# Will this change to a Trainium2 kernel pass its check?

The kernel runs 3 model parts in a row (amd135, samvit, qwen05) on the 8 cores of one Trainium2 chip. It is written with Tile and Bass and kept as a source tree under src/, which a build step joins into one file. The check builds it, runs it in the instruction-level simulator with the race detector on, and compares the outputs with a reference. The source before the change passes.

## The change

~~~diff
--- a/src/amd135/ffn.py
+++ b/src/amd135/ffn.py
@@ -1,12 +1,9 @@
-from src.amd135.config import CHUNKS, EPS, FH, GROUPS
+from src.amd135.config import CHUNKS, EPS, GROUPS
 from src.common import ffn, norm
-from src.common.env import P
+from src.common.activate import Gated
 from src.common.ffn import OTHER, OWN
 from src.common.hidden import Hidden
-from src.common.matmul import HALF
-BLOCKS = FH // P
-PER = HALF // P
-ORDER = [(OWN, b) for b in range(4)] + [(OTHER, b) for b in range(BLOCKS)] + [(OWN, b) for b in range(4, BLOCKS)]
+ORDER = ((OWN, 0), (OTHER, 0), (OTHER, 1), (OWN, 1))
 def run(env, l, talk, xb, window, meanwhile):
     a, pre = env.arena, f"a{l}."
     hT, st = [a[f"{pre}h{i}T"] for i in range(2)], [a[f"{pre}fst{i}"] for i in range(2)]
@@ -21,10 +18,11 @@
     meanwhile()
     env.stream.hold(hT[OTHER][:, 0, :])
     env.stream.open(window)
-    weights = lambda b: [(env.stream.get(f"{pre}w_{n}{b // PER}"), slice(b % PER * P, (b % PER + 1) * P)) for n in ("gate", "up")]
-    Hidden(env, pre[:-1], ORDER, weights, hT, hidT, st).run()
+    weights = lambda g: [env.stream.get(f"{pre}w_{n}{g}") for n in ("gate", "up")]
+    two = lambda n: [a[f"{pre}{n}{i}"] for i in range(2)]
+    Hidden(env, pre[:-1], ORDER, weights, Gated(env, two("silu"), two("hid"), st), hT, hidT, ((2, 3), (0, 1)), (4, 5)).run()
     env.stream.free(*(f"{pre}w_{n}{g}" for g in range(GROUPS) for n in ("gate", "up")))
     down = [env.stream.get(f"{pre}w_down{g}") for g in range(GROUPS)]
-    ffn.finish(env, talk, pre[:-1], xb, hidT, st, down, (4, 2), last=True)
+    ffn.finish(env, talk, pre[:-1], xb, hidT, down, (6, 2), last=True)
     env.stream.free(*(f"{pre}w_down{g}" for g in range(GROUPS)))
 
--- a/src/amd135/plan.py
+++ b/src/amd135/plan.py
@@ -39,8 +39,8 @@
             *(b(f"h{i}T", (P, CHUNKS, P), BF16, (ffn, qkv)[i], ffn) for i in range(2)),
             *(b(f"fst{i}", (P, 16), F32, (ffn, qkv)[i], ffn) for i in range(2)),
             *(b(f"hid{i}T", (P, FH // P, P), BF16, ffn) for i in range(2)),
-            *(b(f"bent{i}", (P, P), BF16, ffn) for i in range(2)),
-            *(b(f"{n}{i}", (P, P), F32, ffn) for n in ("gate", "diag", "wide") for i in range(2)),
+            *(b(f"silu{i}", (P, 512), BF16, ffn) for i in range(2)),
+            *(b(f"hid{i}", (P, 512), BF16, ffn) for i in range(2)),
             b("there", (P, D), F32, ffn),
             b("back", (P, D), F32, qkv, f"a{l + 1}.qkv" if l + 1 < LAYERS else "s.qkv"),
         ]
--- a/src/common/activate.py
+++ b/src/common/activate.py
@@ -1,3 +1,39 @@
+from src.common.env import ACT, ALU
+from src.common.matmul import HALF
 def ready(env, function):
     env.act.activation(env.arena["c.tiny"][:], env.consts.ones[:, :1], function)
+class Gated:
+    def __init__(self, env, silu, hid, scales):
+        self.env, self.silu, self.hid, self.scales = env, silu, hid, scales
+        self.read, self.tiles = [], [*silu, *hid, *scales]
+    def step(self, flow, k, who, g, ps, marks, hid_free):
+        silu, hid, scale = self.silu[k % 2], self.hid[k % 2], self.scales[who][:, 1:2]
+        if k >= 2:
+            flow.wait("act", self.read[k - 2][1])
+        flow.wait("act", marks[0])
+        acted = ("act", flow.mark("act", self.env.act.activation(silu[:], ps[0][:], ACT.Silu, scale=scale)))
+        if hid_free:
+            flow.wait("dve", hid_free)
+        flow.wait("dve", marks[1], acted)
+        mul = self.env.dve.scalar_tensor_tensor(out=hid[:], in0=ps[1][:], scalar=scale, in1=silu[:], op0=ALU.mult, op1=ALU.mult)
+        done = ("dve", flow.mark("dve", mul))
+        self.read.append((acted, done))
+        return done
+class Gelu:
+    def __init__(self, env, pre, hid, bias):
+        self.env, self.pre, self.hid, self.bias = env, pre, hid, bias
+        self.read, self.tiles = [], [*pre, *hid, bias]
+        self.acted = []
+    def step(self, flow, k, who, g, ps, marks, hid_free):
+        pre, hid = self.pre[k % 2], self.hid[k % 2]
+        if k >= 2:
+            flow.wait("dve", self.acted[k - 2])
+        flow.wait("dve", marks[0])
+        add = self.env.dve.tensor_tensor(out=pre[:], in0=ps[0][:], in1=self.bias[:, g * HALF : (g + 1) * HALF], op=ALU.add)
+        self.read.append((("dve", flow.mark("dve", add)),))
+        if hid_free:
+            flow.wait("act", hid_free)
+        flow.wait("act", self.read[k][0])
+        self.acted.append(("act", flow.mark("act", self.env.act.activation(hid[:], pre[:], ACT.Gelu_apprx_tanh))))
+        return self.acted[k]
 
--- a/src/common/ffn.py
+++ b/src/common/ffn.py
@@ -1,20 +1,18 @@
-from src.common.env import ACT, ALU
 from src.common.matmul import project_banks
+from src.common.order import copy_on
 from src.common.routes import WHOLE
 OWN, OTHER = 0, 1
 def share(talk, name, mine, theirs, last=False):
     talk.send(name, lambda r: [(r ^ 1, theirs, mine)], WHOLE, last=last)
     talk.wait(name, WHOLE, [theirs])
-def finish(env, talk, pre, xb, hidT, scales, weights, banks, last):
-    a, scale = env.arena, [s[:, 1:2] for s in scales]
+def finish(env, talk, pre, xb, hidT, weights, banks, last):
+    a = env.arena
     there, back = a[f"{pre}.there"], a[f"{pre}.back"]
     for engine, (cols, ps) in zip(("act", "dve"), project_banks(env, f"{pre}.ps_down", banks[OTHER], hidT[OTHER], weights)):
-        if engine == "act":
-            env.act.activation(there[:, cols], ps[:], ACT.Copy, scale=scale[OTHER])
-        else:
-            env.dve.tensor_scalar(out=there[:, cols], in0=ps[:], scalar1=scale[OTHER], scalar2=None, op0=ALU.mult)
+        copy_on(env, engine, there[:, cols], ps[:])
     share(talk, "y", there[:], back[:], last)
-    for cols, ps in project_banks(env, f"{pre}.ps_down", banks[OWN], hidT[OWN], weights):
-        env.residual.add(ps[:], cols, scale[OWN])
+    out = project_banks(env, f"{pre}.ps_down", banks[OWN], hidT[OWN], weights)
+    for cols, ps in out:
+        env.residual.add(ps[:], cols)
     env.residual.rounded([(slice(None), back)], xb, env.pool)
 
--- a/src/common/hidden.py
+++ b/src/common/hidden.py
@@ -1,63 +1,59 @@
-from src.common.env import ACT, ALU, F32, P
-from src.common.ffn import OTHER, OWN
-from src.common.matmul import accumulate
-BANKS = (0, 1, 2, 3, 6)
-LAG = 3
-SPREAD = {3: OWN, 6: OTHER}
+from src.common.env import BF16, F32, P
+from src.common.matmul import HALF, accumulate
+from src.common.order import alternate
+BLOCKS = HALF // P
 class Hidden:
-    def __init__(self, env, pre, order, weights, hT, hidT, scales):
-        self.env, self.flow, self.order, self.weights = env, env.flow, order, weights
-        self.hT, self.hidT, self.scales = hT, hidT, scales
-        two = lambda n: [env.arena[f"{pre}.{n}{i}"] for i in range(2)]
-        self.gate, self.bent, self.diag, self.wide = two("gate"), two("bent"), two("diag"), two("wide")
-        self.ps = [env.arena.banks(f"{pre}.psU", b, [P, 2, P], F32) for b in BANKS]
-        self.psS = env.arena.banks(f"{pre}.psS", 7, [P, P], F32)
-        self.products, self.acted, self.done, self.spread = [], [], [], {}
+    def __init__(self, env, pre, order, weights, activate, hT, hidT, banks, folds):
+        self.env, self.flow, self.order, self.weights, self.activate = env, env.flow, order, weights, activate
+        self.hT, self.hidT = hT, hidT
+        a, n = env.arena, len(weights(0))
+        self.ps = [[a.banks(f"{pre}.psU", b, [P, HALF], F32) for b in pair] for pair in banks]
+        self.psH = [a.banks(f"{pre}.psH", b, [P, BLOCKS, P], BF16) for b in folds]
+        assert all(len(p) == n for p in self.ps)
+        self.products, self.ready, self.folded, self.left = [], [], [], []
     def run(self):
-        env, flow, tiles, n = self.env, self.flow, {}, len(self.order)
-        ws = list({id(w): w for _, b in self.order for w, _ in self.weights(b)}.values())
+        env, tiles = self.env, {}
+        ws = [w for _, g in self.order for w in self.weights(g)]
+        flat = [t for pair in self.ps for t in pair]
         with env.tc.tile_critical(name="hidden", done=tiles):
-            flow.begin()
-            for k in range(n + LAG + 1):
-                if k < n:
-                    self._product(k)
-                if k in SPREAD:
-                    self._spread(SPREAD[k])
-                if 0 <= k - LAG < n:
-                    self._bend(k - LAG)
-                if k > LAG:
-                    self._multiply(k - LAG - 1)
-            inner = [*self.gate, *self.bent, *self.diag, *self.wide, *self.ps, self.psS]
-            pe, dve = [*self.hT, *ws, env.consts.ones, *inner], [env.consts.ident, *self.scales, self.hidT[OWN], *inner]
-            tiles.update(flow.done({"pe": pe, "act": inner, "dve": dve}))
-            last = max(k for k, (who, _) in enumerate(self.order) if who == OTHER)
-            tiles[flow.sems["dve"], self.done[last][1]] = [self.hidT[OTHER][:]]
-    def _product(self, k):
-        who, b = self.order[k]
-        ps = self.ps[k % len(BANKS)]
-        if k >= len(BANKS):
-            self.flow.wait("pe", self.done[k - len(BANKS)])
-        for i, (w, cols) in enumerate(self.weights(b)):
-            last = accumulate(self.env, ps[:, i, :], [(w[:, c, cols], self.hT[who][:, c, :]) for c in range(w.shape[1])], last=True)
-        self.products.append(("pe", self.flow.mark("pe", last)))
-    def _spread(self, who):
-        env, flow, diag = self.env, self.flow, self.diag[who]
-        scale = self.scales[who][:, 1:2]
-        made = flow.mark("dve", env.dve.tensor_scalar(out=diag[:], in0=env.consts.ident[:], scalar1=scale, scalar2=None, op0=ALU.mult))
-        flow.wait("pe", ("dve", made), *self.spread.values())
-        put = flow.mark("pe", env.pe.matmul(self.psS[:], env.consts.ones[:], diag[:], start=True, stop=True))
-        flow.wait("act", ("pe", put))
-        self.spread[who] = ("act", flow.mark("act", env.act.copy(self.wide[who][:], self.psS[:])))
-    def _bend(self, k):
-        flow, who, gate, bent = self.flow, self.order[k][0], self.gate[k % 2], self.bent[k % 2]
-        flow.wait("dve", self.products[k], self.spread[who], *self.acted[max(k - 2, 0) : max(k - 1, 0)])
-        mul = self.env.dve.tensor_tensor(out=gate[:], in0=self.ps[k % len(BANKS)][:, 0, :], in1=self.wide[who][:], op=ALU.mult)
-        scaled = ("dve", flow.mark("dve", mul))
-        flow.wait("act", scaled, *self.done[max(k - 2, 0) : max(k - 1, 0)])
-        self.acted.append(("act", flow.mark("act", self.env.act.activation(bent[:], gate[:], ACT.Silu))))
-    def _multiply(self, k):
-        flow, (who, b) = self.flow, self.order[k]
-        flow.wait("dve", self.acted[k])
-        mul = self.env.dve.tensor_tensor(out=self.hidT[who][:, b, :], in0=self.ps[k % len(BANKS)][:, 1, :], in1=self.bent[k % 2][:], op=ALU.mult)
-        self.done.append(("dve", flow.mark("dve", mul)))
+            self.flow.begin()
+            for k in range(len(self.order)):
+                self._step(k)
+            self._fold(len(self.order) - 1)
+            inner = self.activate.tiles
+            shared = [*self.hidT, *self.psH]
+            tiles.update(self.flow.done({"pe": [*self.hT, *ws, *flat, *shared, *inner, env.consts.ident], "act": [*flat, *shared, *inner], "dve": [*flat, *shared, *inner]}))
+    def _step(self, k):
+        who, g = self.order[k]
+        marks = []
+        for i, w in enumerate(self.weights(g)):
+            ps = self.ps[k % 2][i]
+            if k >= 2:
+                self.flow.wait("pe", self.activate.read[k - 2][i])
+            last = accumulate(self.env, ps[:], [(self.hT[who][:, c, :], w[:, c, :]) for c in range(w.shape[1])], last=True)
+            marks.append(("pe", self.flow.mark("pe", last)))
+            if i == 0 and k:
+                self._fold(k - 1)
+        self.products.append(marks)
+        hid_free = self.folded[k - 2] if k >= 2 else None
+        self.ready.append(self.activate.step(self.flow, k, who, g, self.ps[k % 2], marks, hid_free))
+        if k:
+            self._leave(k - 1)
+    def _fold(self, k):
+        if k >= 2:
+            self.flow.wait("pe", self.left[k - 2])
+        self.flow.wait("pe", self.ready[k])
+        hid, ps = self.activate.hid[k % 2], self.psH[k % 2]
+        for b in range(BLOCKS):
+            last = self.env.pe.transpose(ps[:, b, :], hid[:, b * P : (b + 1) * P], self.env.consts.ident[:])
+        self.folded.append(("pe", self.flow.mark("pe", last)))
+        if k == len(self.order) - 1:
+            self._leave(k)
+    def _leave(self, k):
+        who, g = self.order[k]
+        engine = alternate(k, "act", "dve")
+        self.flow.wait(engine, self.folded[k])
+        out = self.hidT[who][:, g * BLOCKS : (g + 1) * BLOCKS, :]
+        copy = self.env.act.copy if engine == "act" else self.env.dve.tensor_copy
+        self.left.append((engine, self.flow.mark(engine, copy(out, self.psH[k % 2][:]))))
 
--- a/src/common/residual.py
+++ b/src/common/residual.py
@@ -2,9 +2,8 @@
 class Residual:
     def __init__(self, env, x):
         self.env, self.x, self.due = env, x, None
-    def add(self, term, cols=slice(None), scale=1.0):
-        x = self.x[:, cols]
-        self.env.dve.scalar_tensor_tensor(out=x, in0=term, scalar=scale, in1=x, op0=ALU.mult, op1=ALU.add)
+    def add(self, term, cols=slice(None)):
+        self.env.dve.tensor_tensor(out=self.x[:, cols], in0=term, in1=self.x[:, cols], op=ALU.add)
     def rounded(self, terms, xb, engine):
         x = self.x
         for cols, t in terms:
--- a/src/samvit/early.py
+++ b/src/samvit/early.py
@@ -39,7 +39,7 @@
                     last = env.pe.matmul(ps[:, i, :], w[g][:, c, b * P : (b + 1) * P], self.rows[:, c, :], start=c == 0, stop=c == CHUNKS - 1)
             return last
         self._by_rank("early_up", products, [ps, self.rows, *w])
-        bias = env.columns["e"].some("b_own", BLOCKS).unsqueeze(2).broadcast_to([P, BLOCKS, SEQS])
+        bias = env.columns["e"].some("b_up", BLOCKS).unsqueeze(2).broadcast_to([P, BLOCKS, SEQS])
         env.dve.tensor_tensor(out=self.pre[:], in0=ps[:], in1=bias, op=ALU.add)
         env.act.activation(self.hid[:], self.pre[:], ACT.Gelu_apprx_tanh)
     def down(self):
--- a/src/samvit/ffn.py
+++ b/src/samvit/ffn.py
@@ -1,23 +1,21 @@
 from src.common import ffn, handover, norm
-from src.common.env import ACT, ALU, F32, P
+from src.common.env import ACT, ALU, BF16, F32, P
 from src.common.ffn import OTHER, OWN
 from src.common.matmul import HALF, accumulate, column_groups
-from src.samvit.config import D, EPS, FH, GROUPS
-BLOCKS, PER = FH // P, HALF // P
-ALONE = 4
-UNITS = [(who, b) for who in ((OWN,), (OTHER,)) for b in range(ALONE)] + [((OWN, OTHER), b) for b in range(ALONE, BLOCKS)]
-BANKS, LAST_BANKS = (5, 6, 7), (7, 7, 6, 6)
+from src.samvit.config import D, EPS, GROUPS
+ORDER = ((OWN, 0), (OWN, 1), (OTHER, 0), (OTHER, 1), (OTHER, 2), (OWN, 2))
+BLOCKS = HALF // P
+BANKS = (7, 7, 6, 6)
 class Ffn:
     def __init__(self, env, talk):
         self.env, self.talk, a = env, talk, env.arena
-        self.hT, self.hidT = [a["s.n2.hT"], a["s.other.hT"]], a["s.hidT"]
+        self.hT, self.hidT = [a["s.n2.hT"], a["s.other.hT"]], [a[f"s.hid{i}T"] for i in range(2)]
+        self.pre, self.hid = ([a[f"s.{n}{i}"] for i in range(count)] for n, count in (("pre", 2), ("hid", 3)))
         self.there, self.back = a["s.there"], a["s.back"]
-        self.sums, self.out = {}, 0
+        self.ps, self.sums, self.out = {}, {}, 0
     def do(self, pieces):
         for p in pieces.split():
-            first, _, last = p[1:].partition("-")
-            for i in range(int(first), int(last or first) + 1):
-                getattr(self, p[0])(i)
+            getattr(self, p[0])(int(p[1:]))
     def norm(self):
         env, col = self.env, lambda n: lambda c: self.env.columns["s"].col(n, c)
         norm.ln_features(env, "s.n2", env.arena["x"], col("g_m"), col("b_m"), EPS, (4, 5))
@@ -25,22 +23,30 @@
         env, x = self.env, self.env.arena["x"]
         ffn.share(self.talk, "hT", self.hT[OWN][:], self.hT[OTHER][:])
         env.pool.tensor_tensor(out=x[:], in0=x[:], in1=env.arena["s.b_down"][:], op=ALU.add)
-    def U(self, k):
-        who, b = UNITS[k]
-        w, cols = self.env.stream.get(f"s.w_up{b // PER}"), slice(b % PER * P, (b % PER + 1) * P)
-        ps = self.env.arena.banks("s.psU", BANKS[k % len(BANKS)], [P, len(who), P], F32)
-        for i, one in enumerate(who):
-            accumulate(self.env, ps[:, i, :], [(w[:, c, cols], self.hT[one][:, c, :]) for c in range(w.shape[1])])
-        out = self.hidT[:, b, who[0] : who[-1] + 1, :]
-        self.env.act.activation(out, ps[:], ACT.Gelu_apprx_tanh, bias=self.env.columns["e"].col("b_up", b))
-        if k == len(UNITS) - 1:
+    def P(self, k):
+        who, g = ORDER[k]
+        w, ps = self.env.stream.get(f"s.w_up{g}"), self.env.arena.banks("s.psU", 6 + k % 2, [P, HALF], F32)
+        accumulate(self.env, ps[:], [(self.hT[who][:, c, :], w[:, c, :]) for c in range(w.shape[1])])
+        self.ps[k] = ps
+        if k == len(ORDER) - 1:
             self.env.stream.free(*(f"s.w_up{i}" for i in range(GROUPS)))
+    def A(self, k):
+        g, pre = ORDER[k][1], self.pre[k % 2]
+        bias = self.env.arena["s.b_up"][:, g * HALF : (g + 1) * HALF]
+        self.env.dve.tensor_tensor(out=pre[:], in0=self.ps[k][:], in1=bias, op=ALU.add)
+        self.env.act.activation(self.hid[k % 3][:], pre[:], ACT.Gelu_apprx_tanh)
+    def F(self, k):
+        who, g = ORDER[k]
+        ps = self.env.arena.banks("s.psH", 5, [P, BLOCKS, P], BF16)
+        for b in range(BLOCKS):
+            self.env.pe.transpose(ps[:, b, :], self.hid[k % 3][:, b * P : (b + 1) * P], self.env.consts.ident[:])
+        self.env.act.copy(self.hidT[who][:, g * BLOCKS : (g + 1) * BLOCKS, :], ps[:])
     def D(self, i):
         env, who = self.env, (OTHER, OWN)[i // 2]
         lo, hi = column_groups(D)[i % 2]
-        ps = env.arena.banks("s.ps_down", LAST_BANKS[i], [P, hi - lo], F32)
+        ps, hidT = env.arena.banks("s.ps_down", BANKS[i], [P, hi - lo], F32), self.hidT[who]
         w = [env.stream.get(f"s.w_down{g}") for g in range(GROUPS)]
-        accumulate(env, ps[:], [(self.hidT[:, b, who, :], w[b // PER][:, b % PER, lo:hi]) for b in range(BLOCKS)])
+        accumulate(env, ps[:], [(hidT[:, c, :], w[c // BLOCKS][:, c % BLOCKS, lo:hi]) for c in range(hidT.shape[1])])
         self.sums[i] = ps
         if len(self.sums) == 4:
             env.stream.free(*(f"s.w_down{g}" for g in range(GROUPS)))
@@ -56,6 +62,6 @@
     def E(self, i):
         a, cols = self.env.arena, slice(*column_groups(D)[i])
         y = a["s.y"][:, cols]
-        self.env.pool.tensor_tensor(out=y, in0=self.back[:, cols], in1=a["x"][:, cols], op=ALU.add)
+        self.env.dve.tensor_tensor(out=y, in0=self.back[:, cols], in1=a["x"][:, cols], op=ALU.add)
         handover.rows_to_root(self.talk, f"y1.{i}", y, a[f"s.yall{i}"])
 
--- a/src/samvit/plan.py
+++ b/src/samvit/plan.py
@@ -11,10 +11,11 @@
     qkv, attn, merge, ffn = STAGES
     return [
         *columns.buffers("s", LOADED, TURNED, ffn),
-        *columns.buffers("eb", "a0.qkv", TURNED, HIDDEN),
+        *columns.buffers("eb", "a0.qkv", TURNED, ffn),
         *_early(),
-        b("b_rows", (1, 5 * D), BF16, LOADED, "a0.ffn"),
+        b("b_rows", (1, 5 * D + FH), BF16, LOADED, "a0.ffn"),
         *(b(f"b_{n}", (P, D), BF16, "a0.ffn", last) for n, last in (("q", qkv), ("k", qkv), ("v", qkv), ("o", merge), ("down", ffn))),
+        b("b_up", (P, FH), BF16, "a0.ffn", HIDDEN),
         b("table", (32, HEADS, 480), BF16, "setup", "a0.qkv"),
         b("flips", (32, 4, 32), BF16, "a0.qkv"),
         b("bias", (P, HEADS, 2, P), BF16, "a0.qkv", attn),
@@ -33,7 +34,9 @@
         *(b(f"pT{i}", (P, 4, P), BF16, attn) for i in range(2)),
         *(x for n, s in (("n1", qkv), ("n2", ffn)) for x in (b(n + ".xn", (P, D), BF16, s), b(n + ".hT", (P, CHUNKS, P), BF16, s, "q.out" if n == "n2" else s), b(n + ".stats", (P, 16), F32, s))),
         b("other.hT", (P, CHUNKS, P), BF16, qkv, HIDDEN),
-        b("hidT", (P, FH // P, 2, P), BF16, ffn, DOWN),
+        *(b(f"hid{i}T", (P, FH // P, P), BF16, ffn, DOWN) for i in range(2)),
+        *(b(f"pre{i}", (P, 512), F32, ffn, HIDDEN) for i in range(2)),
+        *(b(f"hid{i}", (P, 512), BF16, ffn, HIDDEN) for i in range(3)),
         b("there", (P, D), F32, HIDDEN, "q.out"),
         b("back", (P, D), F32, qkv, DOWN),
     ]
--- a/src/samvit/setup.py
+++ b/src/samvit/setup.py
@@ -11,12 +11,11 @@
     for n, tile, cols in _biases(env):
         env.pool.dma_start(out=env.arena["s.b_rows"][:, cols], in_=env.ins[f"{KEY}_b_{n}"].unsqueeze(0))
 def own_columns(env):
-    rows = vector_rows(env.ins[f"{KEY}_b_up"])
-    own = rows[bass.ds(env.rank_on_sp // 2 * BLOCKS, BLOCKS), :]
-    env.columns["e"] = Columns(env, "eb", [("b_own", own), ("b_up", rows)], env.sp)
+    rows = vector_rows(env.ins[f"{KEY}_b_up"])[bass.ds(env.rank_on_sp // 2 * BLOCKS, BLOCKS), :]
+    env.columns["e"] = Columns(env, "eb", [("b_up", rows)], env.sp)
 def _biases(env):
     c = 0
-    for n in ("k", "v", "q", "o", "down"):
+    for n in ("k", "v", "q", "o", "up", "down"):
         tile = env.arena[f"s.b_{n}"]
         yield n, tile, slice(c, c + tile.shape[1])
         c += tile.shape[1]
--- a/src/schedule.py
+++ b/src/schedule.py
@@ -32,8 +32,8 @@
 from src.samvit.ffn import Ffn
 STAGES = ["setup", *amd_plan.STAGES, *sam_plan.STAGES, *qwen_plan.STAGES]
 LIMIT = 206 * 1024
-FILL = dict(norm="U12-13", turn="U14-15", scores="D1", part1="C1", part3="D0", mix="C0")
-FILL |= dict(gather="D2 D3 C2 C3 E0 E1")
+FILL = dict(norm="A4 P5", products="A5 F3", turn="F4", turned="F5", scores="D1", part1="C1", part3="D0", mix="C0")
+FILL |= dict(gather="D3 D2 C3 E1 C2 E0")
 BY_HAND = {ENG.PE, ENG.Activation, ENG.DVE, ENG.SP, ENG.Pool}
 def prepare(env, sbuf, psum):
     bufs = [Buf("x", (P, D), F32, "setup", "q.merge"), *consts.buffers(STAGES[-1]), *root.buffers("setup", STAGES[-1])]
@@ -105,17 +105,18 @@
         sam_merge.add_bias(env)
         sam_attention.run(env)
         sam_merge.run(env, sam["merge"])
-        env.stream.open(sam["early"], thin=True)
         ffn, early = Ffn(env, talk), Early(env, talk)
         early.pick_residual()
         ffn.norm()
         early.give_rows(a["s.n2.hT"][:])
         ffn.share()
         early.give_residual()
-        ffn.do("U0-3")
+        env.stream.open(sam["early"], thin=True)
+        ffn.do("P0 A0 P1")
         early.up()
+        ffn.do("F0 A1")
         early.down()
-        ffn.do("U4-11")
+        ffn.do("P2 F1 A2 P3 F2 A3 P4")
         talk.arrive_at_root([handover.rows_at_root(a["a.yall"], "y0")])
         early.arrive(qwen_inputs.residual(env))
         fill = lambda slot: ffn.do(FILL.get(slot, ""))
~~~

## Review

The diff rewrites src/common/hidden.py around flow.wait, flow.mark and flow.done, and drops the scale argument of Residual.add. Where are Flow, Residual.add callers, Gelu, Gated, Hidden, copy_on, alternate, project_banks and ffn.finish defined or used in src/?

~~~text
$ grep -rnE 'class Flow|Flow\(|residual\.add|Gelu|Gated|Hidden\(|def copy_on|def alternate|def project_banks|def accumulate|ffn\.finish|\.finish\(|def banks|import .*Hidden|HALF\b' src
src/samvit/merge.py:13:    ready(env, ACT.Gelu_apprx_tanh)
src/samvit/merge.py:19:        env.residual.add(ps[:], cols)
src/samvit/early.py:44:        env.act.activation(self.hid[:], self.pre[:], ACT.Gelu_apprx_tanh)
src/samvit/ffn.py:4:from src.common.matmul import HALF, accumulate, column_groups
src/samvit/ffn.py:6:BLOCKS, PER = FH // P, HALF // P
src/samvit/ffn.py:35:        self.env.act.activation(out, ps[:], ACT.Gelu_apprx_tanh, bias=self.env.columns["e"].col("b_up", b))
src/samvit/ffn.py:53:            self.env.residual.add(self.sums[i][:], cols)
src/samvit/loads.py:3:from src.common.matmul import HALF
src/samvit/loads.py:9:    group = lambda g: slice(g * HALF, (g + 1) * HALF)
src/schedule.py:44:    env.flow = Flow(env, "flow")
src/common/arena.py:54:    def banks(self, name, first, shape, dtype):
src/common/flow.py:1:class Flow:
src/common/order.py:5:def alternate(i, first, second):
src/common/order.py:7:def copy_on(env, which, out, in_):
src/common/ffn.py:18:        env.residual.add(ps[:], cols, scale[OWN])
src/common/matmul.py:2:HALF = 512
src/common/matmul.py:3:def accumulate(env, out, pairs, last=False):
src/common/matmul.py:7:    return [(c, min(c + HALF, width)) for c in range(0, width, HALF)]
src/common/matmul.py:12:def project_banks(env, name, bank, hT, weights):
src/amd135/attention.py:94:                    self.finish(UNITS[u - 1][0])
src/amd135/attention.py:96:        self.finish(0)
src/amd135/ffn.py:5:from src.common.hidden import Hidden
src/amd135/ffn.py:6:from src.common.matmul import HALF
src/amd135/ffn.py:8:PER = HALF // P
src/amd135/ffn.py:25:    Hidden(env, pre[:-1], ORDER, weights, hT, hidT, st).run()
src/amd135/ffn.py:28:    ffn.finish(env, talk, pre[:-1], xb, hidT, st, down, (4, 2), last=True)
src/amd135/loads.py:2:from src.common.matmul import HALF
src/amd135/loads.py:7:    group = lambda g: slice(g * HALF, (g + 1) * HALF)
src/amd135/qkv.py:6:from src.common.matmul import HALF, accumulate
src/amd135/qkv.py:29:    ps, zero = env.arena.banks("a0.psW", 4, [P, HALF], F32), env.arena["c.zero"]
~~~

The grep showed Flow in src/common/flow.py from line 1, built once at src/schedule.py:44, accumulate and project_banks in src/common/matmul.py, banks at src/common/arena.py:54; no caller printed keeps the old scale argument outside src/common/ffn.py:18, which the diff rewrites. How do wait, mark, begin and done count and order in Flow?

~~~text
$ cat -n src/common/flow.py | sed -n '1,60p'
1	class Flow:
2	    def __init__(self, env, name):
3	        self.env = env
4	        self.engines = {"pe": env.pe, "act": env.act, "dve": env.dve}
5	        self.sems = {n: env.tc.alloc_semaphore(f"{name}_{n}") for n in self.engines}
6	        self.begin()
7	    def begin(self):
8	        self.count = dict.fromkeys(self.engines, 0)
9	        self.seen = {n: dict.fromkeys(self.engines, 0) for n in self.engines}
10	    def mark(self, engine, ins):
11	        ins.then_inc(self.sems[engine], 1)
12	        self.count[engine] += 1
13	        return self.count[engine]
14	    def wait(self, engine, *marks):
15	        for other, count in marks:
16	            if other != engine and count > self.seen[engine][other]:
17	                self.engines[engine].wait_ge(self.sems[other], count)
18	                self.seen[engine][other] = count
19	    def follow(self, engine, ins):
20	        count = self.mark(engine, ins)
21	        self.engines[engine].wait_ge(self.sems[engine], count)
22	    def done(self, tiles):
23	        return {(self.sems[e], self.count[e]): [t[:] for t in ts] for e, ts in tiles.items()}
~~~

The first grep pointed to src/amd135/ffn.py:5-28 as the caller of Hidden and of ffn.finish. In which order do lines before Hidden read hT and the fst tiles and open the stream, and which tiles carry the row scale that Gated now reads in the flow?

~~~text
$ cat -n src/amd135/ffn.py | sed -n '1,32p'
1	from src.amd135.config import CHUNKS, EPS, FH, GROUPS
2	from src.common import ffn, norm
3	from src.common.env import P
4	from src.common.ffn import OTHER, OWN
5	from src.common.hidden import Hidden
6	from src.common.matmul import HALF
7	BLOCKS = FH // P
8	PER = HALF // P
9	ORDER = [(OWN, b) for b in range(4)] + [(OTHER, b) for b in range(BLOCKS)] + [(OWN, b) for b in range(4, BLOCKS)]
10	def run(env, l, talk, xb, window, meanwhile):
11	    a, pre = env.arena, f"a{l}."
12	    hT, st = [a[f"{pre}h{i}T"] for i in range(2)], [a[f"{pre}fst{i}"] for i in range(2)]
13	    hidT = [a[f"{pre}hid{i}T"] for i in range(2)]
14	    xm = a[pre + "xm"]
15	    norm.rms_squares(env, xm, a[pre + "junk"], st[OWN])
16	    norm.rms_features(env, pre + "psT", xm, hT[OWN], lambda c: env.columns["am"].col("g_m", l * CHUNKS + c), (4, 5))
17	    ffn.share(talk, "hT", hT[OWN][:], hT[OTHER][:])
18	    norm.rms_scale(env, st[OWN], EPS)
19	    ffn.share(talk, "st", st[OWN][:, 0:2], st[OTHER][:, 0:2])
20	    env.residual.settle()
21	    meanwhile()
22	    env.stream.hold(hT[OTHER][:, 0, :])
23	    env.stream.open(window)
24	    weights = lambda b: [(env.stream.get(f"{pre}w_{n}{b // PER}"), slice(b % PER * P, (b % PER + 1) * P)) for n in ("gate", "up")]
25	    Hidden(env, pre[:-1], ORDER, weights, hT, hidT, st).run()
26	    env.stream.free(*(f"{pre}w_{n}{g}" for g in range(GROUPS) for n in ("gate", "up")))
27	    down = [env.stream.get(f"{pre}w_down{g}") for g in range(GROUPS)]
28	    ffn.finish(env, talk, pre[:-1], xb, hidT, st, down, (4, 2), last=True)
29	    env.stream.free(*(f"{pre}w_down{g}" for g in range(GROUPS)))
~~~

The first grep pointed to src/schedule.py:44 for Flow, and the diff changes FILL and the order of stream.open and the Ffn letters in that file. Who runs FILL slots, in which order are P, A, F, D, C and E now issued, and which calls lie between them?

~~~text
$ cat -n src/schedule.py | sed -n '30,109p'
30	from src.samvit.config import D as SAM_D
31	from src.samvit.early import Early
32	from src.samvit.ffn import Ffn
33	STAGES = ["setup", *amd_plan.STAGES, *sam_plan.STAGES, *qwen_plan.STAGES]
34	LIMIT = 206 * 1024
35	FILL = dict(norm="U12-13", turn="U14-15", scores="D1", part1="C1", part3="D0", mix="C0")
36	FILL |= dict(gather="D2 D3 C2 C3 E0 E1")
37	BY_HAND = {ENG.PE, ENG.Activation, ENG.DVE, ENG.SP, ENG.Pool}
38	def prepare(env, sbuf, psum):
39	    bufs = [Buf("x", (P, D), F32, "setup", "q.merge"), *consts.buffers(STAGES[-1]), *root.buffers("setup", STAGES[-1])]
40	    bufs += [*amd_plan.buffers(), *sam_plan.buffers(), *qwen_plan.buffers()]
41	    env.arena = a = Arena(sbuf, psum, bufs, STAGES, LIMIT)
42	    env.stream = Stream(env, a.top, LIMIT - a.top)
43	    env.exchange = Exchange(env)
44	    env.flow = Flow(env, "flow")
45	def run(env):
46	    a = env.arena
47	    env.consts = consts.Consts(env)
48	    for i in range(2):
49	        env.sp.dma_start(out=a[f"a0.x{i}"][:], in_=env.ins["amd135_x"][i * P : (i + 1) * P, :])
50	    amd_setup.inputs(env)
51	    amd, sam, qwen = windows.plan(env)
52	    env.stream.open(amd[0]["first"][:1])
53	    amd_setup.later_inputs(env)
54	    env.stream.open(amd[0]["first"][1:])
55	    env.consts.parity(env)
56	    amd_qkv.warm(env, 10)
57	    env.columns["a"].turn(5)
58	    env.rank_on_sp = env.sp.partition_id()
59	    amd_setup.own_rows(env)
60	    sam_setup.own_columns(env)
61	    env.residual = Residual(env, a["x"])
62	    env.residual.restart(a["a0.xb"][:])
63	    amd_layer(env, 0, amd[0], a["a1.xb"], first_extras)
64	    amd_layer(env, 1, amd[1], a["a.y"], second_extras)
65	    sam_and_qwen(env, sam, qwen)
66	def first_extras(env, stage):
67	    if stage == "sends":
68	        sam_setup.flips(env)
69	        amd_setup.masks(env)
70	    elif stage == "arrivals":
71	        sam_setup.position_bias(env)
72	        amd_setup.tables(env, "own")
73	        env.residual.settle()
74	    elif stage == "attention":
75	        sam_setup.inputs(env)
76	    elif stage == "hidden":
77	        sam_setup.repeat_rows(env)
78	def second_extras(env, stage):
79	    if stage == "arrivals":
80	        env.columns["s"].turn(5)
81	        env.columns["e"].turn(5)
82	    elif stage == "attention":
83	        qwen_setup.inputs(env)
84	def amd_layer(env, l, window, out, extras):
85	    partner = ("n1T", "nst1") if l else ()
86	    targets = [env.arena[f"a{l}.{n}"] for n in (*partner, "v", "qT", "kT", "mixed", "h1T", "fst1", "back")]
87	    with env.exchange.open(targets, (*(("n", "nst") if l else ()), "k", "v", "q", "mix", "hT", "st", "y")) as talk:
88	        values = amd_qkv.run(env, l, talk, lambda: extras(env, "sends"))
89	        extras(env, "arrivals")
90	        env.stream.hold(values[:, 0, :])
91	        env.stream.open(window["attention"])
92	        extras(env, "attention")
93	        amd_attention.run(env, l, talk)
94	        amd_merge.run(env, l, window["merge"])
95	        amd_ffn.run(env, l, talk, out, window["hidden"], lambda: extras(env, "hidden"))
96	def sam_and_qwen(env, sam, qwen):
97	    a = env.arena
98	    names = ("s.kT1", "s.v1", "s.other.hT", "s.back", "a.yall", "s.yall0", "s.yall1", "e.rows", "e.res", "e.parts", "q.all", "q.parts")
99	    sends = ("k", "v", "hT", "y", "y0", "rows", "res", "eparts", "y1.0", "y1.1", "all", "parts")
100	    with env.exchange.open([a[n] for n in names], sends) as talk:
101	        y0 = lambda: handover.rows_to_root(talk, "y0", a["a.y"][:], a["a.yall"])
102	        sam_qkv.run(env, talk, a["a.y"], sam["start"], y0, lambda: qwen_setup.turn_cache(env))
103	        env.stream.hold(a["s.v1"][:, :P])
104	        env.stream.open(sam["attention"])
105	        sam_merge.add_bias(env)
106	        sam_attention.run(env)
107	        sam_merge.run(env, sam["merge"])
108	        env.stream.open(sam["early"], thin=True)
109	        ffn, early = Ffn(env, talk), Early(env, talk)
~~~

Flow answered: wait skips waits on its own engine (flow.py:16) and begin sets counts to zero; amd135/ffn.py:15-19 writes both fst tiles. schedule.py:30-109 did not show the FILL reader. Hazards so far: PSUM banks 5-7 shared with Qwen through FILL, b_up/hid lifetimes, order of E1 and E0 sends, Hidden's waits. Where do the slots run?

~~~text
$ cat -n src/schedule.py | sed -n '108,165p'
108	        env.stream.open(sam["early"], thin=True)
109	        ffn, early = Ffn(env, talk), Early(env, talk)
110	        early.pick_residual()
111	        ffn.norm()
112	        early.give_rows(a["s.n2.hT"][:])
113	        ffn.share()
114	        early.give_residual()
115	        ffn.do("U0-3")
116	        early.up()
117	        early.down()
118	        ffn.do("U4-11")
119	        talk.arrive_at_root([handover.rows_at_root(a["a.yall"], "y0")])
120	        early.arrive(qwen_inputs.residual(env))
121	        fill = lambda slot: ffn.do(FILL.get(slot, ""))
122	        first = qwen_qkv.run(env, fill)
123	        env.stream.open(qwen["input"], first)
124	        env.stream.open(qwen["later"])
125	        qwen_attention.run(env, fill)
126	        qwen_merge.run(env, talk, fill)
127	        env.stream.hold(a["q.all"][:, 0, :].bitcast(BF16))
128	        handover.store(env, a["a.y"][:], a["a.yall"], env.outs[0])
129	        qwen_ffn.run(env)
130	        qwen_output.send(env, talk)
131	        talk.arrive_at_root([handover.rows_at_root(a[f"s.yall{i}"], f"y1.{i}") for i in range(2)])
132	        for i, (lo, hi) in enumerate(column_groups(SAM_D)):
133	            handover.store(env, a["s.y"][:, lo:hi], a[f"s.yall{i}"], env.outs[1][:, lo:hi])
134	        qwen_output.run(env, talk)
~~~

schedule.py:121-126 answered where the slots run: fill goes into qwen_qkv.run, qwen_attention.run and qwen_merge.run. F of k=3 feeds nothing before the slots products, turn and turned, so their order and banks decide. Following the call at line 122: where does qwen05/qkv.py call each slot, and which PSUM banks and tiles surround it?

~~~text
$ cat -n src/qwen05/qkv.py | sed -n '1,75p'
1	from src.common.env import ALU, F32, P
2	from src.common.matmul import accumulate
3	from src.qwen05.config import CHUNKS, E, G, KV, MINE, half
4	from src.qwen05.inputs import normed
5	def run(env, fill):
6	    a = env.arena
7	    hT, qk = a["q.hT"], a["q.qk"]
8	    first = normed(env, "g_a", hT[:], lambda: fill("norm"))
9	    wq, wk, wv = (env.stream.get(f"q.w_{n}") for n in "qkv")
10	    ps = a.banks("q.psQ", 2, [P, G + 1, MINE], F32)
11	    for g in range(G):
12	        for k in range(KV):
13	            cols = slice(E * (G * k + g), E * (G * k + g + 1))
14	            accumulate(env, ps[half(k), g, :], [(wq[:, c, cols], hT[:, c, :]) for c in range(CHUNKS)])
15	    accumulate(env, ps[:, G, :], [(wk[:, c, :], hT[:, c, :]) for c in range(CHUNKS)])
16	    psv = a.banks("q.psV", 3, [MINE, P], F32)
17	    accumulate(env, psv[:], [(hT[:, c, :], wv[:, c, :]) for c in range(CHUNKS)])
18	    fill("products")
19	    env.stream.free("q.w_q", "q.w_k", "q.w_v")
20	    bias = env.columns["q"].some("b_qk", G + 1)
21	    env.dve.tensor_tensor(out=qk[:], in0=ps[:], in1=bias.unsqueeze(2).broadcast_to([P, G + 1, MINE]), op=ALU.add)
22	    env.dve.tensor_tensor(out=a["q.vn"][:], in0=psv[:], in1=a["q.b_v"][:], op=ALU.add)
23	    _turn(env, fill)
24	    return first
25	def _turn(env, fill):
26	    a = env.arena
27	    qk, qkb, t = a["q.qk"], a["q.qkb"], a["q.qkt"]
28	    env.act.copy(qkb[:], qk[:])
29	    ps = a.banks("q.psR", 0, [P, G + 1, MINE], F32)
30	    env.pe.matmul(ps[:].rearrange("p g b -> p (g b)"), a["q.turn"][:], qkb[:].rearrange("p g b -> p (g b)"), start=True, stop=True)
31	    fill("turn")
32	    cos, sin = env.columns["q"].col("cos", 0), env.columns["q"].col("sin", 0)
33	    env.dve.tensor_scalar(out=t[:], in0=ps[:], scalar1=sin, scalar2=None, op0=ALU.mult)
34	    out = a["q.qT"][:, :, :G].rearrange("p b g -> p g b")
35	    env.dve.scalar_tensor_tensor(out=out, in0=qk[:, :G, :], scalar=cos, in1=t[:, :G, :], op0=ALU.mult, op1=ALU.add)
36	    env.dve.scalar_tensor_tensor(out=a["q.kn"][:], in0=qk[:, G, :], scalar=cos, in1=t[:, G, :], op0=ALU.mult, op1=ALU.add)
~~~

qwen05/qkv.py:8, 18 and 31 place A4 P5 under norm, A5 F3 under products, F4 under turn, while psQ holds bank 2, psV bank 3 and psR bank 0; the slot turned is not in this file. The diff gives D2 and D3 bank 6 both, and P 6 and 7. What does banks in src/common/arena.py do when two names hold a bank?

~~~text
$ cat -n src/common/arena.py | sed -n '1,75p'
1	from dataclasses import dataclass
2	from src.common.env import BANK, BF16
3	ALIGN, BURST = 32, 256
4	SMALL = 1536
5	def aligned(n, size):
6	    a = BURST if size >= BURST else ALIGN
7	    return -(-n // a) * a
8	@dataclass(frozen=True)
9	class Buf:
10	    name: str
11	    shape: tuple
12	    dtype: object
13	    first: str
14	    last: str
15	    @property
16	    def bytes(self):
17	        n = 2 if self.dtype == BF16 else 4
18	        for d in self.shape[1:]:
19	            n *= d
20	        return aligned(n, n)
21	def place(bufs, stages):
22	    at = {s: i for i, s in enumerate(stages)}
23	    end = lambda b: at[b.last] + (b.bytes <= SMALL)
24	    done, offsets = [], {}
25	    for b in sorted(bufs, key=lambda b: -b.bytes):
26	        lo, hi = at[b.first], end(b)
27	        assert lo <= hi, b
28	        alive = sorted((offsets[o.name], o.bytes) for o in done if at[o.first] <= hi and lo <= end(o))
29	        start = 0
30	        for o, size in alive:
31	            if start + b.bytes <= o:
32	                break
33	            start = max(start, aligned(o + size, b.bytes))
34	        assert b.name not in offsets, b.name
35	        offsets[b.name] = start
36	        done.append(b)
37	    return offsets, aligned(max(offsets[b.name] + b.bytes for b in bufs), BURST)
38	class Arena:
39	    def __init__(self, sbuf, psum, bufs, stages, limit):
40	        self.sbuf, self.psum = sbuf, psum
41	        self.bufs = {b.name: b for b in bufs}
42	        self.offsets, self.top = place(bufs, stages)
43	        self.limit = limit
44	        self.tiles = {}
45	        self.count = 0
46	    def __getitem__(self, name):
47	        if name not in self.tiles:
48	            b = self.bufs[name]
49	            self.tiles[name] = self.sbuf.tile(list(b.shape), b.dtype, name=name.replace(".", "_"), offset=self.offsets[name])
50	        return self.tiles[name]
51	    def at(self, name, shape, dtype, offset):
52	        assert offset >= self.top, (name, offset, self.top)
53	        return self.sbuf.tile(list(shape), dtype, name=name.replace(".", "_"), offset=offset)
54	    def banks(self, name, first, shape, dtype):
55	        self.count += 1
56	        return self.psum.tile(list(shape), dtype, name=f"{name.replace('.', '_')}_{self.count}", offset=first * BANK)
~~~

arena.py:54-56 answered: each call of banks makes a new psum tile at an offset of first times BANK, with no bookkeeping in those lines about an older tile there. Following schedule.py:125: where does qwen05/attention.py run the slots turned (F5, bank 5), scores, part1 and part3, inside or outside a tile_critical, and on which banks?

~~~text
$ cat -n src/qwen05/attention.py | sed -n '1,80p'
1	from src.common.activate import ready
2	from src.common.env import ACT, ALU, BF16, F32, P
3	from src.qwen05.config import BLOCKS, E, G, KV, MINE, PAST, SCALE, group, half
4	COMBOS = [(b, k) for b in range(MINE) for k in range(KV)]
5	PART = 512
6	PARTS = PAST // PART
7	def run(env, fill):
8	    st, axis = env.arena["q.st"], env.axis
9	    s, new = _scores(env, fill)
10	    least, sums, inv = st[:, 26:27], st[:, 30:35], st[:, 36:37]
11	    env.dve.tensor_scalar(out=least, in0=st[:, 25:26], scalar1=-SCALE, scalar2=None, op0=ALU.mult)
12	    for n in range(PARTS):
13	        cols = slice(n * PART, (n + 1) * PART)
14	        env.act.activation(env.arena["q.probs"][:, cols], s[n][:], ACT.Exp, scale=SCALE, bias=least, accum_out=sums[:, n : n + 1])
15	        if n % 2 == 0:
16	            turned = env.arena.banks("q.psP", 6, [P, BLOCKS // 2, MINE * KV, 32], BF16)
17	        _turn(env, n, turned)
18	        if n == 0:
19	            env.act.activation(sums[:, 4:5], new[:], ACT.Exp, scale=SCALE, bias=least)
20	            _new_token(env, sums[:, 4:5])
21	        if n % 2:
22	            _leave(env, n // 2, turned)
23	        fill(f"part{n}")
24	    env.dve.reduce_sum(out=st[:, 35:36], in_=sums, axis=axis.X)
25	    env.dve.reciprocal(out=inv, in_=st[:, 35:36])
26	    env.dve.tensor_scalar(out=env.arena["q.invE"][:], in0=env.arena["q.places"][:], scalar1=inv, scalar2=None, op0=ALU.mult)
27	    _mix(env, fill)
28	def _scores(env, fill):
29	    a, st, axis = env.arena, env.arena["q.st"], env.axis
30	    qT, kT, kn = a["q.qT"], a["q.kT"], a["q.kn"]
31	    new = a.banks("q.Sn", 4, [P, 1], F32)
32	    for b, k in COMBOS:
33	        env.pe.matmul(new[group(b, k), :], qT[half(k), b, :], kn[half(k), b : b + 1], start=True, stop=True)
34	    top, s = st[:, 20:25], []
35	    env.dve.tensor_copy(out=top[:, 4:5], in_=new[:])
36	    for n in range(PARTS):
37	        cols = slice(n * PART, (n + 1) * PART)
38	        s.append(a.banks("q.S", n, [P, PART], F32))
39	        for b, k in COMBOS:
40	            env.pe.matmul(s[n][group(b, k), :], qT[half(k), b, :], kT[half(k), b, cols], start=True, stop=True)
41	        if n == 0:
42	            fill("turned")
43	        env.dve.reduce_max(out=top[:, n : n + 1], in_=s[n][:], axis=axis.X)
44	    ready(env, ACT.Exp)
45	    fill("scores")
46	    env.dve.reduce_max(out=st[:, 25:26], in_=top, axis=axis.X)
47	    return s, new
48	def _turn(env, n, turned):
49	    per = PART // P
50	    for i in range(per):
51	        block = n * per + i
52	        out = turned[:, block % (BLOCKS // 2)].rearrange("p c g -> p (c g)")
53	        env.pe.transpose(out, env.arena["q.probs"][:, block * P : (block + 1) * P], env.consts.ident[:])
54	def _new_token(env, p):
55	    a = env.arena
56	    env.dve.tensor_scalar(out=a["q.pn"][:], in0=a["q.mine"][:], scalar1=p, scalar2=None, op0=ALU.mult)
57	    ps = a.banks("q.psPn", 5, [MINE, P], BF16)
58	    env.pe.transpose(ps[:], a["q.pn"][:], env.consts.ident[:])
59	    env.dve.tensor_copy(out=a["q.pnT"][:], in_=ps[:])
60	def _leave(env, h, turned):
61	    blocks = slice(h * BLOCKS // 2, (h + 1) * BLOCKS // 2)
62	    env.dve.tensor_copy(out=env.arena["q.pT"][:, blocks], in_=turned[:, :, :, :G])
63	def _mix(env, fill):
64	    a, v = env.arena, env.stream.get("q.v")
65	    pT, vn = a["q.pT"], a["q.vn"]
66	    rows = a["q.pnT"][:].rearrange("t (b k g) -> t k b g", b=MINE, k=KV)
67	    o = a.banks("q.O", 5, [P, MINE, G], F32)
68	    for k in range(KV):
69	        env.pe.matmul(o[half(k)], vn[:, half(k)], rows[:, k, :, :G], start=True, stop=False, skip_group_check=True)
70	    for n in range(BLOCKS):
71	        for b, k in COMBOS:
72	            last = n == BLOCKS - 1
73	            env.pe.matmul(o[half(k), b, :], v[:, b, k, n * E : (n + 1) * E], pT[:, n, KV * b + k, :], start=False, stop=last, skip_group_check=True)
74	        if n == BLOCKS // 2:
75	            _spread(env)
76	    fill("mix")
77	    inv = a["q.invF"][:].rearrange("p (b g) -> p b g", b=MINE)
78	    env.dve.tensor_tensor(out=a["q.mixT"][:], in0=o[:], in1=inv, op=ALU.mult)
79	def _spread(env):
80	    a = env.arena
~~~

attention.py:42, 45 and 23 answered: turned, scores, part1 and part3 run outside any tile_critical, and psPn and O use bank 5 only after F5 at line 42. Open: P1 and P4 stay unread in banks 7 and 6 across early and normed, and HIDDEN bounds s.hid, s.pre and s.b_up. Which banks and stages lie there?

~~~text
$ grep -rnE 'banks\(env, f?"[esq]|banks\(f?"[esq]\.|banks\(self|banks\(pre|banks\(f"\{|banks\(n|^HIDDEN|^[A-Z, ]*HIDDEN.* = |^STAGES|^LOADED|^[A-Z, ]*DOWN = |fill\("(norm|gather)|tile_critical' src
src/qwen05/output.py:18:    ps = a.banks("q.psY", 0, [SEQS, CHUNKS, P], BF16)
src/qwen05/inputs.py:10:    ps = a.banks("q.psN", 1, [P, CHUNKS, MINE], F32)
src/qwen05/setup.py:47:            ps = a.banks("q.psK", 4 + (2 * b + h) % 2, [P, half, P], BF16)
src/qwen05/merge.py:10:    ps = a.banks("q.psO", 0, [P, CHUNKS, MINE], F32)
src/qwen05/merge.py:15:    normed(env, "g_m", row[:, :HALF_ROW].bitcast(BF16).rearrange("p (c b) -> p c b", b=MINE), lambda: fill("norm2"))
src/qwen05/merge.py:18:    fill("gather")
src/qwen05/plan.py:5:LOADED, CACHED = "a1.qkv", "s.qkv"
src/qwen05/plan.py:6:STAGES = ["q.in", "q.qkv", "q.attn", "q.merge", "q.ffn", "q.out"]
src/qwen05/attention.py:16:            turned = env.arena.banks("q.psP", 6, [P, BLOCKS // 2, MINE * KV, 32], BF16)
src/qwen05/attention.py:31:    new = a.banks("q.Sn", 4, [P, 1], F32)
src/qwen05/attention.py:38:        s.append(a.banks("q.S", n, [P, PART], F32))
src/qwen05/attention.py:57:    ps = a.banks("q.psPn", 5, [MINE, P], BF16)
src/qwen05/attention.py:67:    o = a.banks("q.O", 5, [P, MINE, G], F32)
src/qwen05/attention.py:81:    ps = a.banks("q.psI", 4, [P, MINE * G], F32)
src/qwen05/ffn.py:11:        ps[n] = a.banks(f"q.ps_{n}", 2 + i, [P, FC, SEQS], F32)
src/qwen05/ffn.py:21:    out = a.banks("q.ps_down", 4, [P, CHUNKS, SEQS], F32)
src/qwen05/qkv.py:8:    first = normed(env, "g_a", hT[:], lambda: fill("norm"))
src/qwen05/qkv.py:10:    ps = a.banks("q.psQ", 2, [P, G + 1, MINE], F32)
src/qwen05/qkv.py:16:    psv = a.banks("q.psV", 3, [MINE, P], F32)
src/qwen05/qkv.py:29:    ps = a.banks("q.psR", 0, [P, G + 1, MINE], F32)
src/samvit/setup.py:42:            ps = a.banks("s.psB", k, [P, 4, P], F32)
src/samvit/merge.py:16:    out = project_banks(env, "s.ps_o", 0, mixT, [env.stream.get("s.w_o")])
src/samvit/early.py:19:        self.psX = env.arena.banks("e.psX", 1, [P, CHUNKS, SEQS], F32)
src/samvit/early.py:34:        ps = env.arena.banks("e.psE", 0, [P, BLOCKS, SEQS], F32)
src/samvit/early.py:48:        ps = env.arena.banks("e.psD", 0, [P, CHUNKS, SEQS], F32)
src/samvit/early.py:61:        with self.env.tc.tile_critical(name=name, done={(sem, 1): [t[:] for t in tiles]}):
src/samvit/plan.py:6:STAGES = ["s.qkv", "s.attn", "s.merge", "s.ffn"]
src/samvit/plan.py:7:LOADED, TURNED = "a0.attn", "a1.qkv"
src/samvit/plan.py:8:HIDDEN, DOWN = "q.attn", "q.merge"
src/samvit/attention.py:18:        self.s = [[a.banks("s.S", 2 * k + i, [P, 2, P], F32) for i in range(2)] for k in range(2)]
src/samvit/attention.py:19:        self.psP = [a.banks("s.psP", 4 + k, [P, 4, P], BF16) for k in range(2)]
src/samvit/attention.py:20:        self.o = a.banks("s.O", 6, [P, HEADS, E], F32)
src/samvit/ffn.py:31:        ps = self.env.arena.banks("s.psU", BANKS[k % len(BANKS)], [P, len(who), P], F32)
src/samvit/ffn.py:41:        ps = env.arena.banks("s.ps_down", LAST_BANKS[i], [P, hi - lo], F32)
src/samvit/qkv.py:29:    ps = env.arena.banks(f"s.ps_{n}", bank, [P, D], F32)
src/schedule.py:33:STAGES = ["setup", *amd_plan.STAGES, *sam_plan.STAGES, *qwen_plan.STAGES]
src/common/transpose.py:4:    ps = env.arena.banks(name, bank, [P, len(blocks), P], BF16)
src/common/chain.py:24:        with self.env.tc.tile_critical(name=name, done=done):
src/common/arena.py:54:    def banks(self, name, first, shape, dtype):
src/common/stream.py:63:        with env.tc.tile_critical(name=f"load{self.count}", done={(sem, LANDED * len(pieces)): [tile[:]]}):
(54 lines in all)
~~~

The list answered for banks and stages: early uses 0 and 1, normed 1, qkv 2, 3, 0, so P1, P4, P5 and F3-F4 stand alone in 5-7; samvit/plan.py:8 sets HIDDEN to q.attn, covering F5. Following the diff's E1 before E0: how do send and arrive_at_root order and count names?

~~~text
$ grep -rnE 'def |sems?\b|wait_ge|then_inc|queue|names|order|assert|last|for ' src/common/exchange.py
8:def transfers(rank, to, lanes, dst, src, end):
10:    assert rows % PORT == 0, (src.shape, lanes)
11:    for i, e in enumerate(lanes):
13:        for k in range(rows // PORT):
20:    def __init__(self, env, cc, names):
22:        self.arrive = dict(zip(names, cc.sems))
23:        self.local, self.spread = cc.sems[len(names) :]
25:    def send(self, name, moves, width=PAIR, last=False):
27:        for rank, places in arms(self.env):
28:            out = [self._transfers(name, rank, to, places[to], width, dst, src) for to, dst, src in moves(rank)]
29:            for k in range(0, len(out), TARGETS):
30:                self.cc.remote_dma_fused([t for ts in out[k : k + TARGETS] for t in ts], local_sem=self.local)
31:            if last:
33:    def arrive_at_root(self, waits, last=False):
34:        for rank, _ in arms(self.env):
35:            if last:
37:            for name, count, acquire in waits if rank == 0 else []:
39:    def _wait_for_reads(self, rank):
40:        done = [(width, src) for moves, width in self.sent for _, _, src in moves(rank)]
42:            self.cc.wait_inc(self.local, sum(w for w, _ in done), acquire_for_writing=[s for _, s in done], block_collective=True)
43:    def _transfers(self, name, rank, to, at, width, dst, src):
44:        end = lambda ap: bass.Dst(ap, rid=at.rid, pnc=at.pnc, write_sem=self.arrive[name].sem)
46:    def gather(self, name, dst, src, pattern):
48:        n = cc.remote_dma_broadcast_einops(dst, src, remote_sem=self.arrive[name], repeat=pattern, local_sem=self.spread)
51:    def wait(self, name, n, acquire):
54:    def __init__(self, env):
57:    def open(self, outs, names):
58:        args = dict(replica_groups=GROUP, sems=len(names) + 2, shared_outs=[o[:] for o in outs], alternate_barrier_sems=True)
60:            yield Talk(self.env, cc, names)
~~~

exchange.py:22, 44 and 51 answered: each name has an own arrival semaphore, so y1.1 before y1.0 mixes no counts; local is waited at lines 39-42 as a sum. Open is the b_up path: the diff puts up before down in _biases and widens b_rows. Do inputs and repeat_rows in src/samvit/setup.py keep slices and banks right?

~~~text
$ cat -n src/samvit/setup.py | sed -n '1,60p'
1	from concourse import bass
2	from src.common import root
3	from src.common.columns import Columns, vector_rows
4	from src.common.env import ALU, F32, P
5	from src.common.order import alternate, copy_on
6	from src.samvit.config import HEADS, KEY, SCALE
7	from src.samvit.early import BLOCKS
8	def inputs(env):
9	    names = ("g_a", "b_a", "g_m", "b_m", "b_down")
10	    env.columns["s"] = Columns(env, "s", [(n, vector_rows(env.ins[f"{KEY}_{n}"])) for n in names], env.pool)
11	    for n, tile, cols in _biases(env):
12	        env.pool.dma_start(out=env.arena["s.b_rows"][:, cols], in_=env.ins[f"{KEY}_b_{n}"].unsqueeze(0))
13	def own_columns(env):
14	    rows = vector_rows(env.ins[f"{KEY}_b_up"])
15	    own = rows[bass.ds(env.rank_on_sp // 2 * BLOCKS, BLOCKS), :]
16	    env.columns["e"] = Columns(env, "eb", [("b_own", own), ("b_up", rows)], env.sp)
17	def _biases(env):
18	    c = 0
19	    for n in ("k", "v", "q", "o", "down"):
20	        tile = env.arena[f"s.b_{n}"]
21	        yield n, tile, slice(c, c + tile.shape[1])
22	        c += tile.shape[1]
23	def repeat_rows(env):
24	    for _, tile, cols in _biases(env):
25	        env.pool.partition_broadcast(tile[:], env.arena["s.b_rows"][:, cols])
26	    root.recall(env)
27	def flips(env):
28	    flip, pool = env.arena["s.flips"], env.pool
29	    pool.memset(flip[:], 0.0)
30	    for i, value in ((0, 1 / SCALE), (3, 1 / (P * SCALE))):
31	        out = flip[:, i]
32	        pool.affine_select(out=out, in_=out, compare_op=ALU.not_equal, fill=value, base=-31, pattern=[[1, 32]], channel_multiplier=1)
33	    for i in range(2):
34	        weight = env.consts.odd[:32, i : i + 1]
35	        pool.tensor_scalar(out=flip[:, 1 + i], in0=flip[:, 3], scalar1=weight, scalar2=None, op0=ALU.mult)
36	def position_bias(env):
37	    a = env.arena
38	    table, flip = env.stream.get("s.table"), a["s.flips"]
39	    for g in range(0, HEADS, 4):
40	        heads = slice(g, g + 4)
41	        for k, sources in enumerate((((0, P),), ((1, 0), (2, 2 * P)))):
42	            ps = a.banks("s.psB", k, [P, 4, P], F32)
43	            for m in range(4):
44	                band = slice(96 - 32 * m, 128 - 32 * m)
45	                for i, (f, first) in enumerate(sources):
46	                    cols = slice(first + 32 * m, first + 32 * m + P)
47	                    env.pe.matmul(ps[band], flip[:, f], table[:, heads, cols], start=i == 0, stop=i == len(sources) - 1)
48	            copy_on(env, alternate(k, "act", "dve"), a["s.bias"][:, heads, k, :], ps[:])
~~~

setup.py:11-12 and 19-25 answered: both loops use one slice generator, so up gets its own FH columns and b_rows of 5*D + FH fits; no bank is used. Open is FILL's D3 D2 C3 E1 C2 E0 with D3 and D2 in bank 6. Following the diff's hunk in src/samvit/ffn.py: what does C do per index?

~~~text
$ cat -n src/samvit/ffn.py | sed -n '36,64p'
36	        if k == len(UNITS) - 1:
37	            self.env.stream.free(*(f"s.w_up{i}" for i in range(GROUPS)))
38	    def D(self, i):
39	        env, who = self.env, (OTHER, OWN)[i // 2]
40	        lo, hi = column_groups(D)[i % 2]
41	        ps = env.arena.banks("s.ps_down", LAST_BANKS[i], [P, hi - lo], F32)
42	        w = [env.stream.get(f"s.w_down{g}") for g in range(GROUPS)]
43	        accumulate(env, ps[:], [(self.hidT[:, b, who, :], w[b // PER][:, b % PER, lo:hi]) for b in range(BLOCKS)])
44	        self.sums[i] = ps
45	        if len(self.sums) == 4:
46	            env.stream.free(*(f"s.w_down{g}" for g in range(GROUPS)))
47	    def C(self, i):
48	        cols = slice(*column_groups(D)[i % 2])
49	        if i < 2:
50	            self.env.dve.tensor_copy(out=self.there[:, cols], in_=self.sums[i][:])
51	            self.out += 1
52	        else:
53	            self.env.residual.add(self.sums[i][:], cols)
54	        if i < 2 and self.out == 2:
55	            ffn.share(self.talk, "y", self.there[:], self.back[:])
56	    def E(self, i):
57	        a, cols = self.env.arena, slice(*column_groups(D)[i])
58	        y = a["s.y"][:, cols]
59	        self.env.pool.tensor_tensor(out=y, in0=self.back[:, cols], in1=a["x"][:, cols], op=ALU.add)
60	        handover.rows_to_root(self.talk, f"y1.{i}", y, a[f"s.yall{i}"])
~~~

The last lines answered: C takes columns by i % 2, shares y after two copies, and C2 and C3 each add own columns, so C3 before C2 keeps the values. Still open are the SBUF and stream size, the order in which loads land after the moved stream.open, and what tile_critical makes of done lists. Does the check pass?

## Verdict

1. Hidden now puts tokens on partitions, scales in Gated, transposes in _fold and copies in _leave; before, the scale was spread to a wide tile and applied again in finish.
2. Waits (flow.py:14-18): gate bank 2 is rewritten after act 1, up bank 3 after dve 1; silu waits for read[k-2][1], hid for folded[k-2], psH for left[k-2]. Each of these marks is issued before its waiter, so no cycle is seen. The final counts cover hidT, banks, silu, hid and scales.
3. Scale: both factors use st[:, 1:2], written or shared at amd135/ffn.py:15-19; dropping it in finish keeps the values. Entry waits of tile_critical were not read, but they are likely sound.
4. FILL: A4 P5, A5 F3, F4 (qkv.py:8, 18, 31) and F5 (attention.py:42) use banks 5-7; the neighbours hold 0-4, and psPn and O take bank 5 later. HIDDEN is q.attn (samvit/plan.py:8), so hid2 lives through F5, and F5 precedes D2 and D3.
5. D3 and D2 share bank 6: D2 must wait for C3, which stands ahead of C2 on DVE, so no cycle.
6. b_up slices agree between setup.py:11-12 and 24-25.
7. Open: SBUF size with larger buffers, load order after the moved open, done with repeated tiles. These weigh most, but likely hold.

Forecast: passes.

## The check

~~~text
tile_stack_amd135_samvit_qwen05.py: 51 modules, 1960 lines
Relative error of output 0 in the simulator: 6.340e-03
Relative error of output 1 in the simulator: 7.968e-03
Relative error of output 2 in the simulator: 8.570e-03
1 passed
~~~

## What the pass rests on

The check passed, so the SBUF size, load order and done lists held in this run. By the diff, the waits on left, hid_free and read look implied by other waits, while ready[k] in _fold alone orders the DVE write of hid before the PE transposes. How does the simulator's detector report such a pair?

~~~text
$ grep -rnE 'RaceCondition|SemaphoreRace|uninitialized|potentially conflicting' lib/concourse
(library or docs, not printed)
~~~

The stubs named RaceCondition, in lib/concourse/race_detector.pyi lines 41-54, and a separate uninitialized-read check, but those lines did not show how a pair is reported. The wait on ready[k] in _fold is chosen, as the waits on left, hid_free and read look implied by other waits. Without it, does the run fail, and on hid?

In Hidden._fold, wait("pe", self.ready[k]) holds the PE transposes of activate.hid[k % 2] until the DVE multiply of Gated.step has written that tile. For fold 0 Flow gives PE no other wait on DVE or ACT: in step 1 it sets no wait before the matmuls. Without the line nothing orders the DVE write and the PE read inside tile_critical, so a data race should be reported on the hid tiles. The multiply likely ends in time for fold 0, while the first matmuls of step 1 run, so an unwritten read is less likely.

~~~diff
--- a/src/common/hidden.py
+++ b/src/common/hidden.py
@@ -42,7 +42,6 @@
     def _fold(self, k):
         if k >= 2:
             self.flow.wait("pe", self.left[k - 2])
-        self.flow.wait("pe", self.ready[k])
         hid, ps = self.activate.hid[k % 2], self.psH[k % 2]
         for b in range(BLOCKS):
             last = self.env.pe.transpose(ps[:, b, :], hid[:, b * P : (b + 1) * P], self.env.consts.ident[:])
~~~

The build should succeed and the run should stop with a RaceCondition between the DVE write of an a0 hid tile and a PE transpose that reads it, likely at fold 0 of layer 0.

~~~text
tile_stack_amd135_samvit_qwen05.py: 51 modules, 1959 lines
E   concourse.bass_interp.WorkerRaceCondition: Worker process crashed during simulation: 3 (exit code 1), 4 (exit code 1)
E   Worker 3 raised bass_rust.RaceCondition: Single-core race (core 2)
E   READ(a0_hid0_3063) without proper synchronization with prior op WRITE(a0_hid0_3063) which is DVE instruction #86, but this READ is only synchronized with DVE instructions through #84.
E   Prior Instruction I-3089 : DVE TensorScalarPtr wait:S[Pool_88]>=13 out=[dt.bfloat16@a0_hid0_3063_set:[[512, 128], [1, 512]]] in=[dt.float32@a0_psU_39_3066_set:[[512, 128], [1, 512]], dt.float32@a0_fst0_2743_set+1:[[16, 128], [1, 1]], dt.bfloat16@a0_silu0_3061_set:[[512, 128], [1, 512]]] op0=AluOpType.mult reverse0=False op1=AluOpType.mult reverse1=False apply_transpose=False is_tensor_scalar_addr=False is_scalar_tensor_tensor=True is_tensor_tensor_scan=False negate_second_output=False  update:S[flow_dve]++1 layer=timed_kernel
E   Current Instruction I-3096 :  PE Matmult out=[dt.bfloat16@a0_psH_42_3069_set:[[512, 128], [1, 128]]] in=[dt.bfloat16@c_ident_102_set:[[128, 128], [1, 128]], dt.bfloat16@a0_hid0_3063_set:[[512, 128], [1, 128]]] start_tensor_calc=True stop_tensor_calc=True is_transpose=True tile_size=(128, 128) tile_position=(0, 0)  layer=timed_kernel
E   Prior WRITE AP: PhysicalAccessPattern(ap=[[512, 128], [1, 512]], offset=0, dtype=dt.bfloat16, dynamic_ap_info=None, memref='a0_hid0_3063', memsetref='a0_hid0_3063_set', shape_register=None, bass_ap=None)
E   Current READ AP: PhysicalAccessPattern(ap=[[512, 128], [1, 128]], offset=0, dtype=dt.bfloat16, dynamic_ap_info=None, memref='a0_hid0_3063', memsetref='a0_hid0_3063_set', shape_register=None, bass_ap=None)
E   Shadow view of prior WRITE:2541
E   Shadow view of current READ:2627
E   Prior Instruction Traceback:
E     File "test_sim_stack_amd135_samvit_qwen05.py", line 1161, in test_tile_stack_amd135_samvit_qwen05
E       _rtest()
E     File "test_sim_stack_amd135_samvit_qwen05.py", line 867, in test_tile_stack_amd135_samvit_qwen05
E       _ret = tile_stack_amd135_samvit_qwen05_kernel(tc, ins, outs)
E     File "src/main.py:17, in tile_stack_amd135_samvit_qwen05_kernel
E       schedule__run(env)
E     File "src/schedule.py:63, in schedule__run
E       schedule__amd_layer(env, 0, amd[0], a["a1.xb"], schedule__first_extras)
E     File "src/schedule.py:95, in schedule__amd_layer
E       amd135_ffn__run(env, l, talk, out, window["hidden"], lambda: extras(env, "hidden"))
E     File "src/amd135/ffn.py:23, in amd135_ffn__run
E       common_hidden__Hidden(env, pre[:-1], amd135_ffn__ORDER, weights, common_activate__Gated(env, two("silu"), two("hid"), st), hT, hidT, ((2, 3), (0, 1)), (4, 5)).run()
E     File "src/common/hidden.py:21, in run
E       self._step(k)
E     File "src/common/hidden.py:39, in _step
E       self.ready.append(self.activate.step(self.flow, k, who, g, self.ps[k % 2], marks, hid_free))
E     File "src/common/activate.py:18, in step
E       mul = self.env.dve.scalar_tensor_tensor(out=hid[:], in0=ps[1][:], scalar=scale, in1=silu[:], op0=common_env__ALU.mult, op1=common_env__ALU.mult)
E   Current Instruction Traceback:
E     File "test_sim_stack_amd135_samvit_qwen05.py", line 1161, in test_tile_stack_amd135_samvit_qwen05
E       _rtest()
E     File "test_sim_stack_amd135_samvit_qwen05.py", line 867, in test_tile_stack_amd135_samvit_qwen05
E       _ret = tile_stack_amd135_samvit_qwen05_kernel(tc, ins, outs)
E     File "src/main.py:17, in tile_stack_amd135_samvit_qwen05_kernel
E       schedule__run(env)
E     File "src/schedule.py:63, in schedule__run
E       schedule__amd_layer(env, 0, amd[0], a["a1.xb"], schedule__first_extras)
E     File "src/schedule.py:95, in schedule__amd_layer
E       amd135_ffn__run(env, l, talk, out, window["hidden"], lambda: extras(env, "hidden"))
E     File "src/amd135/ffn.py:23, in amd135_ffn__run
...
E     File "src/common/hidden.py:47, in _fold
E       last = self.env.pe.transpose(ps[:, b, :], hid[:, b * common_env__P : (b + 1) * common_env__P], self.env.consts.ident[:])
E   caused by RuntimeError: in instruction I-3096: OpDebugInfo(OpDebugInfoData { op_name: None, tensorizer_id: None, filename: Some("tile_stack_amd135_samvit_qwen05.py"), lineno: Some(954), bass_funcname: Some("common_hidden__Hidden._fold"), kernel_name: Some("test_tile_stack_amd135_samvit_qwen05:timed_kernel"), 
E   (The other workers' errors are in this exception's `raised`, and on stderr.)
1 failed
~~~

## Why

In src/common/hidden.py, _fold makes PE wait for ready[k], the flow_dve count that Gated.step marks after its DVE multiply writes hid, before PE transposes that tile into psH. With only this wait removed, the kernel built, and worker 3 raised RaceCondition on a0_hid0 between that multiply and a transpose in _fold; the changed kernel with the wait passed. The runs do not isolate the other Hidden waits, the FILL order, bank 6 shared by D3 and D2, or the lifetime of s.hid2; none was altered alone. In Hidden, before and after the change, a tile that one engine writes inside the critical block and another reads there is handed over by a Flow mark on which the reader waits; with the wait for hid dropped the run raced, and with it kept the check passed.

Read before the verdict: src/common/flow.py:1-60, src/amd135/ffn.py:1-32, src/schedule.py:30-109, src/schedule.py:108-165, src/qwen05/qkv.py:1-75, src/common/arena.py:1-75, src/qwen05/attention.py:1-80, src/samvit/setup.py:1-60, src/samvit/ffn.py:36-64.
